# Will this change to a Trainium2 kernel pass its check?

The kernel runs 3 model parts in a row (pe, gru, lumina) on the 8 cores of one Trainium2 chip. It is written with Tile and Bass and kept as a source tree under src/, which a build step joins into one file. The check builds it, runs it in the instruction-level simulator with the race detector on, and compares the outputs with a reference. The source before the change passes.

## The change

~~~diff
--- a/src/gru/layer.py
+++ b/src/gru/layer.py
@@ -1,6 +1,7 @@
 from src.common import tables
 from src.common.lines import Batch
-from src.gru import load, output, steps
+from src.gru import load, output, state, steps
+from src.gru.config import KC
 def prefetch(k):
     up = k.up_done
     for items, mark in ((load.input_weights(k), up[0]), (load.recurrent_weights(k), up[3]), (load.output_weights(k), up[5])):
@@ -12,9 +13,18 @@
         k.pool.after(line, mark)
     load.small(k, batch)
     return batch
-def run(k, y, small, between=()):
-    sb = k.sb
-    g = steps.run(k, y, small, between)
+class Entry:
+    def __init__(self, k, small):
+        self.k, self.g, self.small, self.spread = k, steps.Steps(), small, None
+    def chunk(self, c, mark):
+        if c == 0:
+            steps.first_state(self.k, self.g, self.small)
+        if c < KC:
+            self.spread = state.spread_input(self.k, c, mark)
+        self.last = mark
+def run(k, entry, between=()):
+    sb, g = k.sb, entry.g
+    steps.run(k, g, entry.spread, entry.last, between)
     tables.use(k, tables.ATTENTION)
     late = output.rows(k, g, 4, 2, 0, [(k.dve, g.mul_n[5])], sb.g_y1[:, 1])
     return g, late, lambda: output.rows(k, g, 0, 4, 2, [(k.act, g.sig_z[5])], sb.g_y1[:, 0])
--- a/src/gru/state.py
+++ b/src/gru/state.py
@@ -1,14 +1,12 @@
 from src.common.names import P
 from src.gru.config import EACH, FIRST_BLOCK, KC, SEQ, STEPS
 BANK_A, BANK_B = 5, 6
-def spread_input(k, y):
-    nc, sb = k.nc, k.sb
-    k.dve.after(k.dve, y[KC - 1])
-    for c in range(KC):
-        src = sb.pe_y0[:, c, SEQ * FIRST_BLOCK : SEQ * (FIRST_BLOCK + STEPS)].rearrange("p (s b) -> p s b", b=SEQ)
-        dst = sb.g_xT[:, c].rearrange("p s (two b) -> p s two b", two=2)
-        inst = nc.vector.tensor_copy(dst, src.unsqueeze(2).broadcast_to([P, STEPS, 2, SEQ]))
-    return k.dve.mark(inst)
+def spread_input(k, c, mark):
+    sb = k.sb
+    src = sb.pe_y0[:, c, SEQ * FIRST_BLOCK : SEQ * (FIRST_BLOCK + STEPS)].rearrange("p (s b) -> p s b", b=SEQ)
+    dst = sb.g_xT[:, c].rearrange("p s (two b) -> p s two b", two=2)
+    k.dve.after(k.dve, mark)
+    return k.dve.mark(k.nc.vector.tensor_copy(dst, src.unsqueeze(2).broadcast_to([P, STEPS, 2, SEQ])))
 def compact(k, g, s):
     k.dve.after(k.act, g.heads[s + 1])
     k.dve.after(k.dve, g.tails[s + 1])
--- a/src/gru/steps.py
+++ b/src/gru/steps.py
@@ -21,12 +21,14 @@
             rhs = by_gate[:, cols, EACH * j : EACH * (j + 1)]
             inst = nc.tensor.matmul(out[32 * j : 32 * j + 32, 0:n], lhsT=k.sb.k_ones[0:1, 0:32], rhs=rhs, start=False, stop=True, skip_group_check=True)
     return k.pe.mark(inst)
-def input_part(k, g, s):
-    sb, x = k.sb, k.sb.g_xT[:, :, s]
+def input_r(k, g, s):
+    sb = k.sb
     k.pe.after(k.dve, g.mul_n.get(s - 2))
-    products(k, x, sb.g_w_in, "r", sb.bank(BANKS_A[s % 2]), True, sb.g_b_in[:, :])
+    products(k, sb.g_xT[:, :, s], sb.g_w_in, "r", sb.bank(BANKS_A[s % 2]), True, sb.g_b_in[:, :])
+def input_zn(k, g, s):
+    sb = k.sb
     k.pe.after(k.act, g.sig_z.get(s - 2))
-    return products(k, x, sb.g_w_in, "z n", sb.bank(BANKS_B[s % 2]), True, sb.g_b_in[:, :])
+    return products(k, sb.g_xT[:, :, s], sb.g_w_in, "z n", sb.bank(BANKS_B[s % 2]), True, sb.g_b_in[:, :])
 def keep_xn(k, g, s, mark):
     sb = k.sb
     k.act.after(k.pe, mark)
@@ -63,30 +65,31 @@
     g.new[s] = k.dve.mark(k.nc.vector.tensor_add(sb.g_h[:, (s + 1) % 2], sb.g_n[:, :], sb.g_u[:, :]))
     k.act.after(k.dve, g.new[s])
     k.dve.after(k.dve, g.new[s])
-def run(k, y, small, between):
-    nc, sb = k.nc, k.sb
-    g = Steps()
+def first_state(k, g, small):
     small.done(k.dve)
     small.done(k.pe)
-    first = k.dve.mark(nc.vector.tensor_copy(sb.g_h[:, 0], sb.g_hb[:, :]))
-    g.turned[0], g.heads[0], g.tails[0] = state.turn(k, 0, [(k.dve, y[7])])
-    spread = state.spread_input(k, y)
+    first = k.dve.mark(k.nc.vector.tensor_copy(k.sb.g_h[:, 0], k.sb.g_hb[:, :]))
+    g.turned[0], g.heads[0], g.tails[0] = state.turn(k, 0, [])
+    k.dve.after(k.dve, first)
+def run(k, g, spread, y_last, between):
     for i in range(2):
         k.stream.wait(k.pe, f"g_w_in{i}")
     k.pe.after(k.dve, spread)
-    k.dve.after(k.dve, first)
-    keep_xn(k, g, 0, input_part(k, g, 0))
+    k.pe.after(k.dve, y_last)
+    input_r(k, g, 0)
+    keep_xn(k, g, 0, input_zn(k, g, 0))
     for i in range(8):
         k.stream.wait(k.pe, f"g_w_back{i}")
     for s in range(STEPS):
         ready = gates(k, g, s, state_part(k, g, s))
         if s + 1 < STEPS:
-            mark = input_part(k, g, s + 1)
+            mark = input_zn(k, g, s + 1)
         if s < len(between):
             between[s]()
         g.turned[s + 1], g.heads[s + 1], g.tails[s + 1] = state.turn(k, s + 1, [(k.dve, ready)])
         keep_state(k, g, s)
         if s + 1 < STEPS:
+            input_r(k, g, s + 1)
             keep_xn(k, g, s + 1, mark)
         g.compact[s] = state.compact(k, g, s)
     return g
--- a/src/lumina/attention.py
+++ b/src/lumina/attention.py
@@ -10,7 +10,7 @@
     for h in range(HEADS):
         ps = sb.bank(BANKS_MAX[h])
         for t in range(TILES):
-            inst = nc.tensor.matmul(ps[:, t * TOKENS : (t + 1) * TOKENS], lhsT=sb.l_qa[0:64, h, t * P : (t + 1) * P], rhs=sb.l_ka[0:64, h], start=True, stop=True)
+            inst = nc.tensor.matmul(ps[:, t * TOKENS : (t + 1) * TOKENS], lhsT=sb.l_qa[:, h, t * P : (t + 1) * P], rhs=sb.l_ka[:, h], start=True, stop=True)
         k.dve.after(k.pe, k.pe.mark(inst))
         maxima[h] = k.dve.mark(nc.vector.reduce_max(out=sb.l_m2[:, 2 * h : 2 * h + 2], in_=ps.rearrange("p (t n) -> p t n", t=TILES), axis=AXIS.X))
     ring = softmax.Pass(BANK_ROWS)
@@ -20,7 +20,7 @@
         ps = sb.bank(BANKS_SCORE[h])
         k.pe.after(k.act, rows[h])
         for t in range(TILES):
-            inst = nc.tensor.matmul(ps[:, t * TOKENS : (t + 1) * TOKENS], lhsT=sb.l_ka[0:65, h, t * P : (t + 1) * P], rhs=sb.l_qa[0:65, h], start=True, stop=True)
+            inst = nc.tensor.matmul(ps[:, t * TOKENS : (t + 1) * TOKENS], lhsT=sb.l_ka[:, h, t * P : (t + 1) * P], rhs=sb.l_qa[:, h], start=True, stop=True)
         k.act.after(k.pe, k.pe.mark(inst))
         probs[h] = k.act.mark(nc.scalar.activation(out=sb.l_PT[:, h].rearrange("p t n -> p (t n)"), in_=ps, func=ACT.Exp, scale=SCALE))
     for h in range(HEADS):
--- a/src/lumina/enter.py
+++ b/src/lumina/enter.py
@@ -3,7 +3,7 @@
 from src.common.names import ALU, P
 from src.lumina import load, mod
 from src.lumina.config import EPS, KC, SHIFT_A, XC
-BANK_X, BANK_N, BANKS_ANGLES = 5, 6, (0, 1)
+BANK_X, BANK_N, BANKS_ANGLES = 5, 6, (4, 7)
 def turn(k, rows, mark, bank, out, copier):
     ps = k.sb.bank_bf(bank)[:, 0 : XC * 32]
     k.pe.after(*mark)
@@ -33,15 +33,21 @@
     k.pool.after(k.dve, turn(k, sb.l_n[0:32, :], (k.dve, n), BANK_N, sb.l_nT[:, :, :], k.dve))
     k.x.gather("nall", sb.l_nall[:, :, :, :].rearrange("p r c t -> p r (c t)"), sb.l_nT[:, :, :].rearrange("p c t -> p (c t)"), (k.pool, "mod"))
     return x
-def prepare(k):
-    nc, sb = k.nc, k.sb
+def load_angles(k):
     batch = Batch(k.tc, "l_angles")
+    k.pool.after(k.pe, k.down_done)
     load.angles(k, batch)
-    nc.vector.memset(sb.l_va[:, :, :, :], 1.0)
-    ones = k.dve.mark(nc.vector.memset(sb.l_ka[64:65, :, :], 1.0))
+    return batch
+def tables(k, batch):
+    sb = k.sb
     batch.done(k.pool)
     jobs = [(sb.l_angn[:, i], out[:, :].rearrange("p (c s b) -> p s c b", s=2, b=16)) for i, out in enumerate((sb.l_cosT, sb.l_sinT))]
-    return rope.tables(k, jobs, sb.l_angx, BANKS_ANGLES), ones
+    return rope.tables(k, jobs, sb.l_angx, BANKS_ANGLES)
+def blank(k):
+    nc, sb = k.nc, k.sb
+    nc.vector.memset(sb.l_qa[64:128, :, :], 0.0)
+    nc.vector.memset(sb.l_ka[64:128, :, :], 1.0)
+    return k.dve.mark(nc.vector.memset(sb.l_va[:, :, :, :], 1.0))
 def spread(k, gains):
     nc, sb = k.nc, k.sb
     k.x.arrived(k.dve, "nall")
--- a/src/lumina/layer.py
+++ b/src/lumina/layer.py
@@ -10,18 +10,21 @@
     def __init__(self, k):
         self.k, self.mark = k, None
         self.silu = mod.condition(k)
+        self.batch, self.angles = enter.load_angles(k), None
     def part(self, first, count):
         self.mark = mod.columns(self.k, self.silu, first, count)
         if first + count == 9:
             mod.send(self.k, self.mark)
-    def calls(self):
-        return [lambda: None, lambda: None] + [lambda i=i: self.part(3 * i, 3) for i in range(3)]
-def run(k, g, late, early, y1):
+    def turn_angles(self):
+        self.angles = enter.tables(self.k, self.batch)
+    def calls(self, first):
+        return [first, self.turn_angles] + [lambda i=i: self.part(3 * i, 3) for i in range(3)]
+def run(k, g, late, early, angles, y1):
     sb = k.sb
     x = enter.norm_and_send(k, g, late)
     y1.send(k, 64, 32, sb.g_y1[0:32, 1], (k.act, late))
     y1.send(k, 0, 64, sb.g_y1[0:64, 0], (k.act, early()))
-    angles, ones = enter.prepare(k)
+    ones = enter.blank(k)
     h = enter.spread(k, mod.gains(k))
     turns, v = project.run(k, h, angles, ones)
     mixed = attention.run(k, turns, v)
--- a/src/lumina/plan.py
+++ b/src/lumina/plan.py
@@ -20,10 +20,10 @@
     ("l_nT", L0 + 1536, (P, 6, 32), BF, "l_in", "l_in"),
     ("l_nall", L0 + 2304, (P, 8, 6, 32), BF, "gru_out", "l_in"),
     ("l_xT", L1, (P, 6, 32), BF, "l_in", "l_wo"),
-    ("l_angn", L1 + 384, (P, 2, 2, 32), BF, "l_in", "l_in"),
-    ("l_angx", L0 + 5376, (P, 8, 2, 32, 2), BF, "l_in", "l_in"),
-    ("l_cosT", L1 + 640, (P, 256), BF, "l_in", "l_qkv"),
-    ("l_sinT", L1 + 1152, (P, 256), BF, "l_in", "l_qkv"),
+    ("l_angx", W0 + 84480, (P, 8, 2, 32, 2), BF, "gru", "gru"),
+    ("l_angn", W0 + 86528, (P, 2, 2, 32), BF, "gru", "gru"),
+    ("l_cosT", W0 + 86784, (P, 256), BF, "gru", "l_qkv"),
+    ("l_sinT", W0 + 87296, (P, 256), BF, "gru", "l_qkv"),
     ("l_recv", V0, (P, 8, 384), BF, "l_in", "l_down"),
     ("l_h2all", V0 + 6144, (P, 8, 12, 32), BF, "l_in", "l_ff"),
     ("l_hT", V0 + 12288, (P, 12, 256), BF, "l_in", "l_qkv"),
--- a/src/pe/attention.py
+++ b/src/pe/attention.py
@@ -63,6 +63,7 @@
         for which in range(2):
             k.pe.after(p.turns[i, which].adder, p.turns[i, which].done)
     k.pe.after(k.dve, p.values[last])
+    k.pe.after(k.pool, p.blank)
     tables.use(k, tables.ATTENTION)
     for unit in max_units(k, s, 0):
         unit()
--- a/src/pe/first.py
+++ b/src/pe/first.py
@@ -4,23 +4,22 @@
 LAST = {3: 0, 7: 1, 9: 2}
 def blank(k):
     nc, sb = k.nc, k.sb
-    nc.vector.memset(sb.pe_va[:, :, 64:192], 1.0)
-    nc.vector.memset(sb.pe_qa[64:128, :, :], 0.0)
-    m = k.dve.mark(nc.vector.memset(sb.pe_ka[64:128, :, :], 0.0))
-    k.dve.after(k.dve, m)
-    return k.dve.mark(nc.vector.memset(sb.pe_ka[64:65, :, :], 1.0))
+    k.pool.chain(nc.gpsimd.memset(sb.pe_va[:, :, 64:192], 1.0))
+    k.pool.chain(nc.gpsimd.memset(sb.pe_qa[64:128, :, :], 0.0))
+    return k.pool.chain(nc.gpsimd.memset(sb.pe_ka[64:128, :, :], 1.0))
 def run(k, loads):
     sb = k.sb
     n, p = norm.Norm(), project.Chunks()
-    blank(k)
     loads.consts.done(k.pe)
+    loads.angles.done(k.pool)
+    jobs = [(sb.pe_angn[:, i, c[0] : c[0] + c[1]], columns(out, c)) for c in CHUNKS for i, out in enumerate((sb.pe_cosT, sb.pe_sinT))]
+    tables = rope.tables(k, jobs, sb.pe_angx, (4, 5))
     norm.stats(k, n, 0, loads.x[0])
     norm.rows(k, n, 0)
     norm.stats(k, n, 1, loads.x[1])
     norm.rows(k, n, 1)
     norm.scale(k, n, 0)
     norm.turn(k, n, 0, (0, 1))
-    scaled, bias = project.fold(k, loads.qkv, loads.early)
     marks = {}
     for t in range(2, TILES + 4):
         if t < TILES:
@@ -30,9 +29,7 @@
             norm.scale(k, n, t - 1)
             norm.turn(k, n, t - 1, (0, 1))
         if t == 3:
-            loads.angles.done(k.pool)
-            jobs = [(sb.pe_angn[:, i, c[0] : c[0] + c[1]], columns(out, c)) for c in CHUNKS for i, out in enumerate((sb.pe_cosT, sb.pe_sinT))]
-            tables = rope.tables(k, jobs, sb.pe_angx, (4, 5))
+            scaled, bias = project.fold(k, loads.qkv, loads.early)
         i = LAST.get(t - 3)
         if i is not None:
             project.turn(k, p, i, CHUNKS[i], tables, k.dve if i == 2 else k.pool)
@@ -41,6 +38,6 @@
         if i is not None:
             marks[i] = project.products(k, p, i, CHUNKS[i], [(k.act, n.copied[t - 1]), (k.dve, scaled)])
             project.raw(k, p, i, CHUNKS[i][3], marks[i])
-    k.norms = n
+    k.norms, p.blank = n, blank(k)
     return p
 
--- a/src/pe/layer.py
+++ b/src/pe/layer.py
@@ -12,12 +12,12 @@
         self.x = [Batch(tc, f"x{t}") for t in range(TILES)]
 def start(k):
     loads = Loads(k)
+    load.angles(k, loads.angles)
+    consts.load(k, loads.consts)
     load.x_tiles(k, loads.x)
+    vectors.load_early(k, loads.early)
+    load.projection_weights(k, loads.qkv)
     vectors.load_late(k, loads.late)
-    consts.load(k, loads.consts)
-    load.projection_weights(k, loads.qkv)
-    vectors.load_early(k, loads.early)
-    load.angles(k, loads.angles)
     return loads
 def run(k):
     nc, sb = k.nc, k.sb
@@ -38,9 +38,10 @@
     tables.use(k, tables.GELU)
     act, x2_mark = mlp.up(k, h2)
     tables.use(k, tables.GATES)
+    for line in (k.act, k.dve):
+        k.x.departed(line, k.x.sent)
     gru_layer.prefetch(k)
     lumina_layer.prefetch_early(k)
-    small = gru_layer.small_loads(k, [(k.pe, k.wo_done)])
-    y = mlp.down(k, act, x2_mark)
-    return y, mlp.rows(k, y), small
+    entry = gru_layer.Entry(k, gru_layer.small_loads(k, [(k.pe, k.wo_done)]))
+    return mlp.down(k, act, x2_mark, entry.chunk), entry
 
--- a/src/pe/mlp.py
+++ b/src/pe/mlp.py
@@ -23,7 +23,7 @@
     bias = sb.v_bdls[:, :].unsqueeze(2).broadcast_to([P, KC, OWN])
     k.dve.after(k.dve, ready)
     return act, k.dve.mark(nc.vector.tensor_tensor(out=sb.pe_x2[:, :, :], in0=sb.pe_x2[:, :, :], in1=bias, op=ALU.add))
-def down(k, act, x2_mark):
+def down(k, act, x2_mark, follow):
     nc, sb = k.nc, k.sb
     y = {}
     for m in range(KC):
@@ -42,6 +42,7 @@
         y[m] = k.dve.mark(
             nc.vector.scalar_tensor_tensor(out=sb.pe_y0[:, m], in0=ps, scalar=vectors.col(k, "pe_ls_m", m), in1=sb.pe_x2[:, m], op0=ALU.mult, op1=ALU.add)
         )
+        follow(m, y[m])
     k.down_done = k.pe.n
     return y
 def rows(k, y):
@@ -52,9 +53,8 @@
         nc.tensor.transpose(a[:, m * P : (m + 1) * P], sb.pe_y0[:, m, 0:P], sb.k_ident[:, :])
         inst = nc.tensor.transpose(b[:, m * P : (m + 1) * P], sb.pe_y0[:, m, P:OWN], sb.k_ident[:, :])
     turned = k.pe.mark(inst)
-    for line in (k.act, k.dve):
-        line.after(k.pe, turned)
-        k.x.departed(line, k.x.sent)
+    k.act.after(k.pe, turned)
+    k.dve.after(k.pe, turned)
     wide = k.act.mark(nc.scalar.copy(sb.pe_y0n[:, 0], a))
     return wide, k.dve.mark(nc.vector.tensor_copy(sb.pe_y0n[0:32, 1], b))
 
--- a/src/schedule.py
+++ b/src/schedule.py
@@ -2,18 +2,20 @@
 from src.gru import layer as gru
 from src.lumina import layer as lumina
 from src.pe import layer as pe
+from src.pe import mlp
 def run(k):
     sb = k.sb
     y0, y1, y2 = Rows(k, "y0", 160, 1024), Rows(k, "y1", 96, 768), Rows(k, "y2", 32, 1536)
-    with k.tc.tile_critical(name="pe"):
-        y, (wide, narrow), small = pe.run(k)
-        y0.send(k, 0, 128, sb.pe_y0n[:, 0], (k.act, wide))
-        y0.send(k, 128, 32, sb.pe_y0n[0:32, 1], (k.dve, narrow))
-    with k.tc.tile_critical(name="gru_lumina"):
+    with k.tc.tile_critical(name="trunk"):
+        y, entry = pe.run(k)
         lumina.prefetch_late(k)
         beside = lumina.Beside(k)
-        g, late, early = gru.run(k, y, small, beside.calls())
-        rows = lumina.run(k, g, late, early, y1)
+        def rows_of_y0():
+            wide, narrow = mlp.rows(k, y)
+            y0.send(k, 0, 128, sb.pe_y0n[:, 0], (k.act, wide))
+            y0.send(k, 128, 32, sb.pe_y0n[0:32, 1], (k.dve, narrow))
+        g, late, early = gru.run(k, entry, beside.calls(rows_of_y0))
+        rows = lumina.run(k, g, late, early, beside.angles, y1)
         y2.send(k, 0, 32, sb.l_yn[:, :], (k.act, rows))
         k.x.departed(k.pool, k.x.sent)
         for out in (y0, y1, y2):
~~~

## Review

The change moves the y0 row transposes into the GRU steps, merges two critical sections, moves angle tiles to W0 and moves memsets to the pool engine. Which files make up src/, so that each touched path can be opened?

~~~text
$ wc -l src/*
    1 src/NAME
  206 src/build.py
   29 src/common/arena.py
   30 src/common/consts.py
   26 src/common/exchange.py
   29 src/common/lines.py
    7 src/common/names.py
   38 src/common/norm.py
   19 src/common/results.py
   42 src/common/rope.py
   53 src/common/softmax.py
   23 src/common/stream.py
    6 src/common/tables.py
   60 src/common/vectors.py
    5 src/gru/config.py
   20 src/gru/layer.py
   18 src/gru/load.py
   21 src/gru/output.py
   23 src/gru/plan.py
   29 src/gru/state.py
   92 src/gru/steps.py
   40 src/lumina/attention.py
   10 src/lumina/config.py
   54 src/lumina/enter.py
   30 src/lumina/layer.py
   21 src/lumina/load.py
   51 src/lumina/mlp.py
   33 src/lumina/mod.py
   38 src/lumina/output.py
   56 src/lumina/plan.py
   62 src/lumina/project.py
   19 src/lumina/reduce.py
   35 src/main.py
   71 src/pe/attention.py
   13 src/pe/config.py
   45 src/pe/first.py
   45 src/pe/layer.py
   32 src/pe/load.py
   59 src/pe/mlp.py
   40 src/pe/norm.py
   48 src/pe/output.py
   45 src/pe/plan.py
   84 src/pe/project.py
   23 src/schedule.py
 1731 total
~~~

The listing shows 44 files. How do Line, Batch, after, mark, chain and done work in lines.py?

~~~text
$ grep -rnE . src/common/lines.py
1:class Line:
2:    def __init__(self, tc, engine, name):
3:        self.e, self.name = engine, name
4:        self.sem = tc.alloc_semaphore(f"line_{name}")
5:        self.n = 0
6:        self.seen = {}
7:    def mark(self, inst):
8:        inst.then_inc(self.sem, 1)
9:        self.n += 1
10:        return self.n
11:    def chain(self, inst):
12:        value = self.mark(inst)
13:        self.after(self, value)
14:        return value
15:    def after(self, line, value):
16:        if value and self.seen.get(line.name, 0) < value:
17:            self.e.wait_ge(line.sem, value)
18:            self.seen[line.name] = value
19:class Batch:
20:    def __init__(self, tc, name):
21:        self.name, self.sem, self.n = name, tc.alloc_semaphore(f"batch_{name}"), 0
22:    def load(self, engine, out, in_):
23:        engine.dma_start(out=out, in_=in_).then_inc(self.sem, 16)
24:        self.n += 16
25:        return self
26:    def done(self, line):
27:        if line.seen.get(self.name, 0) < self.n:
28:            line.e.wait_ge(self.sem, self.n)
29:            line.seen[self.name] = self.n
~~~

lines.py shows that Line.mark increments one semaphore per engine, chain makes the engine wait for itself, and Batch.done waits for all counted loads. Where do the plan rows of src/pe lie, and until which stage?

~~~text
$ grep -rnE . src/pe/plan.py
1:from src.common.names import BF, F32, P
2:W_QKV, W_O, W_UP, W_DN, A0 = 4096, 10240, 26624, 92160, 157696
3:X_TILES = W_DN + 45056
4:DN_HEAD = 20
5:ROWS = (
6:    ("w_qkv", W_QKV, (P, 3, 8, P), BF, "start", "qkv"),
7:    ("w_o", W_O, (P, 8, 1024), BF, "start", "wo"),
8:    ("w_up", W_UP, (P, 8, 8, 512), BF, "start", "up"),
9:    ("w_dn", W_DN, (P, DN_HEAD, 1024), BF, "start", "down"),
10:    ("w_dn_tail", W_DN + DN_HEAD * 2048, (P, 32 - DN_HEAD, 1024), BF, "att", "down"),
11:    ("pe_x", X_TILES, (P, 10, 1024), BF, "start", "qkv"),
12:    ("pe_hT", A0, (P, 8, 1280), BF, "start", "qkv"),
13:    ("pe_hn", A0 + 20480, (P, 2, 1024), BF, "start", "qkv"),
14:    ("pe_qb", A0 + 24576, (P, 2, 512), BF, "start", "qkv"),
15:    ("pe_t1", A0 + 26624, (P, 2, 512), BF, "start", "qkv"),
16:    ("pe_t2", W_DN + 40960, (P, 2, 512), BF, "start", "qkv"),
17:    ("pe_cvb", A0 + 28672, (P, P), F32, "start", "qkv"),
18:    ("pe_qa", A0 + 29184, (P, 2, 1280), BF, "start", "att"),
19:    ("pe_ka", A0 + 34304, (P, 2, 1280), BF, "start", "att"),
20:    ("pe_va", A0 + 39424, (P, 10, 256), BF, "start", "att"),
21:    ("pe_cosT", A0 + 44544, (P, 1280), BF, "start", "qkv"),
22:    ("pe_sinT", A0 + 47104, (P, 1280), BF, "start", "qkv"),
23:    ("pe_mixall", A0 + 49664, (P, 8, 160), BF, "start", "wo"),
24:    ("v_bqkv", A0 + 53504, (1, 3, P), BF, "start", "qkv"),
25:    ("pe_angn", A0 + 52224, (P, 2, 10, 32), BF, "start", "qkv"),
26:    ("pe_angx", W_DN + 43008, (P, 8, 2, 32, 2), BF, "start", "qkv"),
27:    ("pe_PT0", A0, (P, 10, 512), BF, "att", "att"),
28:    ("pe_PT1", A0 + 10240, (P, 10, 512), BF, "att", "att"),
29:    ("pe_m2", A0 + 20480, (P, 2, 8, 2), F32, "att", "att"),
30:    ("pe_m1", A0 + 20608, (P, 2, 8), F32, "att", "att"),
31:    ("pe_ln", A0 + 20672, (P, 512), F32, "att", "att"),
32:    ("pe_rl", A0 + 22720, (P, 512), F32, "att", "att"),
33:    ("pe_mix", A0 + 24768, (P, 8, 160), BF, "att", "wo"),
34:    ("pe_xo", A0 + 44544, (P, 2, 1024), BF, "att", "att"),
35:    ("pe_xT", A0 + 52224, (P, 8, 160), BF, "att", "wo"),
36:    ("pe_x2", A0, (P, 8, 160), F32, "wo", "down"),
37:    ("pe_x2b", A0 + 5120, (P, 8, 160), BF, "wo", "wo"),
38:    ("pe_c", A0 + 7680, (P, 8, 160), F32, "wo", "wo"),
39:    ("pe_sq", A0 + 12800, (P, 8, 160), BF, "wo", "wo"),
40:    ("pe_h2", A0 + 15360, (P, 8, 160), BF, "wo", "up"),
(45 lines in all)
~~~

The pe rows put A0 at 157696 and w_dn from 92160 until stage down, with pe_x, pe_t2 and pe_angx under w_dn_tail. Where do the lumina tiles lie, since the changed rows at W0 + 84480 share a region with others?

~~~text
$ grep -rnE '^    \("|^[A-Z].*=.*[0-9]' src/lumina/plan.py
3:W0 = 68608
4:V0 = 4096
5:L0, L1 = A0, A0 + 29184 + 18048
7:    ("l_w_qkv", W0, (P, 12, 576), BF, "down", "l_qkv"),
8:    ("l_w_o", W0 + 13824, (P, 2, 1536), BF, "down", "l_wo"),
9:    ("l_w_mod", W0 + 19968, (P, 12, 1152), BF, "gru", "gru"),
10:    ("l_w_gate", W0 + 47616, (P, 12, 512), BF, "gru", "l_ff"),
11:    ("l_w_up", W0 + 59904, (P, 12, 512), BF, "gru", "l_ff"),
12:    ("l_w_down", W0 + 72192, (P, 4, 1536), BF, "gru", "l_down"),
13:    ("l_silu", 3264, (P, 12), BF, "start", "gru"),
14:    ("l_modown", 3296, (P, 9), F32, "start", "gru"),
15:    ("l_mod", 3360, (P, 8, 9), F32, "start", "end"),
16:    ("l_g1", 3648, (P, 12), F32, "start", "end"),
17:    ("l_g2", 3712, (P, 12), F32, "start", "end"),
18:    ("l_th", 3776, (P, 12), F32, "start", "gru"),
19:    ("l_n", L0, (P, 768), BF, "l_in", "l_in"),
20:    ("l_nT", L0 + 1536, (P, 6, 32), BF, "l_in", "l_in"),
21:    ("l_nall", L0 + 2304, (P, 8, 6, 32), BF, "gru_out", "l_in"),
22:    ("l_xT", L1, (P, 6, 32), BF, "l_in", "l_wo"),
23:    ("l_angn", L1 + 384, (P, 2, 2, 32), BF, "l_in", "l_in"),
24:    ("l_angx", L0 + 5376, (P, 8, 2, 32, 2), BF, "l_in", "l_in"),
25:    ("l_cosT", L1 + 640, (P, 256), BF, "l_in", "l_qkv"),
26:    ("l_sinT", L1 + 1152, (P, 256), BF, "l_in", "l_qkv"),
27:    ("l_recv", V0, (P, 8, 384), BF, "l_in", "l_down"),
28:    ("l_h2all", V0 + 6144, (P, 8, 12, 32), BF, "l_in", "l_ff"),
29:    ("l_hT", V0 + 12288, (P, 12, 256), BF, "l_in", "l_qkv"),
30:    ("l_sq", V0 + 18432, (P, 3, 256), BF, "l_qkv", "l_qkv"),
31:    ("l_rs", V0 + 19968, (P, 3, 256), F32, "l_qkv", "l_qkv"),
32:    ("l_ln", V0 + 23040, (P, 3, 256), F32, "l_qkv", "l_qkv"),
33:    ("l_qg", V0 + 26112, (P, 3, 256), BF, "l_qkv", "l_qkv"),
34:    ("l_t1", V0 + 27648, (P, 3, 256), BF, "l_qkv", "l_qkv"),
35:    ("l_t2", V0 + 29184, (P, 3, 256), BF, "l_qkv", "l_qkv"),
36:    ("l_qa", V0 + 30720, (P, 3, 256), BF, "l_in", "l_att"),
37:    ("l_ka", V0 + 32256, (P, 3, 256), BF, "l_in", "l_att"),
38:    ("l_va", V0 + 33792, (P, 2, 3, 128), BF, "l_in", "l_att"),
39:    ("l_PT", V0 + 35328, (P, 3, 2, 256), BF, "l_att", "l_att"),
40:    ("l_lnr", V0 + 38400, (P, 2, 256), F32, "l_att", "l_att"),
41:    ("l_rl", V0 + 40448, (P, 2, 256), F32, "l_att", "l_att"),
42:    ("l_m2", V0 + 42496, (P, 6), F32, "l_att", "l_att"),
43:    ("l_mix", V0 + 42528, (P, 2, 256), BF, "l_att", "l_wo"),
(52 lines in all)
~~~

l_w_down ends at W0 + 72192 + 4*1536*2 = W0 + 84480, where the moved l_angx begins, and W0 + 87296 + 512 = W0 + 87808 is below A0. Hazards to check: the PSUM banks of state.turn against those of mlp.down; banks 4 and 7 of angles against the GRU banks; the transpose banks of y0. Which banks and waits does mlp.down have?

~~~text
$ cat -n src/pe/mlp.py | sed -n '1,59p'
1	from src.common import vectors
2	from src.common.names import ACT, ALU, P
3	from src.pe.config import HIDDEN, KC, OWN
4	from src.pe.plan import DN_HEAD
5	HC = HIDDEN // P
6	BANKS = (0, 1, 2, 3, 6, 7, 4, 5)
7	BANKS_ROWS = (6, 7)
8	def up(k, ready):
9	    nc, sb = k.nc, k.sb
10	    act = {}
11	    k.pe.after(k.dve, ready)
12	    for j in range(HC):
13	        ps = sb.bank(BANKS[j % 8])[:, 0:OWN]
14	        if j % 4 == 0:
15	            k.stream.wait(k.pe, f"w_up{j // 4}")
16	        k.pe.after(k.act, act.get(j - 8))
17	        for c in range(KC):
18	            inst = nc.tensor.matmul(ps, lhsT=sb.w_up[:, j // 4, c, (j % 4) * P : (j % 4 + 1) * P], rhs=sb.pe_h2[:, c], start=(c == 0), stop=(c == KC - 1))
19	        k.act.after(k.pe, k.pe.mark(inst))
20	        act[j] = k.act.mark(nc.scalar.activation(out=sb.pe_hid[:, j], in_=ps, func=ACT.Gelu_apprx_tanh, bias=vectors.col(k, "pe_b_up", j), scale=1.0))
21	        if j % 4 == 3:
22	            k.up_done[j // 4] = k.pe.n
23	    bias = sb.v_bdls[:, :].unsqueeze(2).broadcast_to([P, KC, OWN])
24	    k.dve.after(k.dve, ready)
25	    return act, k.dve.mark(nc.vector.tensor_tensor(out=sb.pe_x2[:, :, :], in0=sb.pe_x2[:, :, :], in1=bias, op=ALU.add))
26	def down(k, act, x2_mark):
27	    nc, sb = k.nc, k.sb
28	    y = {}
29	    for m in range(KC):
30	        ps = sb.bank(BANKS[m % 4])[:, 0:OWN]
31	        k.pe.after(k.act, act[24 + m % 4])
32	        k.pe.after(k.dve, y.get(m - 4))
33	        for j in range(HC):
34	            if m == 0:
35	                k.pe.after(k.act, act[j])
36	                if j % 4 == 0:
37	                    k.stream.wait(k.pe, f"w_dn{j // 4}")
38	            w = sb.w_dn[:, j] if j < DN_HEAD else sb.w_dn_tail[:, j - DN_HEAD]
39	            inst = nc.tensor.matmul(ps, lhsT=w[:, m * P : (m + 1) * P], rhs=sb.pe_hid[:, j], start=(j == 0), stop=(j == HC - 1))
40	        k.dve.after(k.pe, k.pe.mark(inst))
41	        k.dve.after(k.dve, x2_mark)
42	        y[m] = k.dve.mark(
43	            nc.vector.scalar_tensor_tensor(out=sb.pe_y0[:, m], in0=ps, scalar=vectors.col(k, "pe_ls_m", m), in1=sb.pe_x2[:, m], op0=ALU.mult, op1=ALU.add)
44	        )
45	    k.down_done = k.pe.n
46	    return y
47	def rows(k, y):
48	    nc, sb = k.nc, k.sb
49	    a, b = sb.bank_bf(BANKS_ROWS[0]), sb.bank_bf(BANKS_ROWS[1])[0:32]
50	    for m in range(KC):
51	        k.pe.after(k.dve, y[m])
52	        nc.tensor.transpose(a[:, m * P : (m + 1) * P], sb.pe_y0[:, m, 0:P], sb.k_ident[:, :])
53	        inst = nc.tensor.transpose(b[:, m * P : (m + 1) * P], sb.pe_y0[:, m, P:OWN], sb.k_ident[:, :])
54	    turned = k.pe.mark(inst)
55	    for line in (k.act, k.dve):
56	        line.after(k.pe, turned)
57	        k.x.departed(line, k.x.sent)
58	    wide = k.act.mark(nc.scalar.copy(sb.pe_y0n[:, 0], a))
59	    return wide, k.dve.mark(nc.vector.tensor_copy(sb.pe_y0n[0:32, 1], b))
~~~

mlp.down uses banks 0 to 3 and PE waits there for act[0] to act[31] at m = 0; rows at lines 49 to 59 transposes into banks 6 and 7 with waits on y only, then lets act read bank 6 and dve bank 7. Which banks and PE waits do the GRU steps have around between[0]?

~~~text
$ cat -n src/gru/steps.py | sed -n '1,80p'
1	from src.common.names import ACT, ALU
2	from src.gru import state
3	from src.gru.config import EACH, GROUPS, KC, STEPS
4	BANKS_A, BANKS_B = (0, 1), (2, 3)
5	GATES = {"r": slice(0, 1), "z": slice(1, 2), "r n": slice(0, 3, 2), "z n": slice(1, 3)}
6	class Steps:
7	    def __init__(self):
8	        self.sig_z, self.mul_n, self.copied, self.turned, self.heads, self.tails = {}, {}, {}, {}, {}, {}
9	        self.new, self.compact = {}, {}
10	def products(k, lhs, w, gates, out, start, bias=None):
11	    nc, cols = k.nc, GATES[gates]
12	    n = EACH * len(range(3)[cols])
13	    for c in range(KC):
14	        by_gate = w[:, c].rearrange("p (g n) -> p g n", g=3)
15	        for j in range(GROUPS):
16	            rhs = by_gate[:, cols, EACH * j : EACH * (j + 1)]
17	            inst = nc.tensor.matmul(out[32 * j : 32 * j + 32, 0:n], lhsT=lhs[:, c], rhs=rhs, start=start and c == 0, stop=c == KC - 1, skip_group_check=True)
18	    if bias is not None:
19	        by_gate = bias.rearrange("p (g n) -> p g n", g=3)
20	        for j in range(GROUPS):
21	            rhs = by_gate[:, cols, EACH * j : EACH * (j + 1)]
22	            inst = nc.tensor.matmul(out[32 * j : 32 * j + 32, 0:n], lhsT=k.sb.k_ones[0:1, 0:32], rhs=rhs, start=False, stop=True, skip_group_check=True)
23	    return k.pe.mark(inst)
24	def input_part(k, g, s):
25	    sb, x = k.sb, k.sb.g_xT[:, :, s]
26	    k.pe.after(k.dve, g.mul_n.get(s - 2))
27	    products(k, x, sb.g_w_in, "r", sb.bank(BANKS_A[s % 2]), True, sb.g_b_in[:, :])
28	    k.pe.after(k.act, g.sig_z.get(s - 2))
29	    return products(k, x, sb.g_w_in, "z n", sb.bank(BANKS_B[s % 2]), True, sb.g_b_in[:, :])
30	def keep_xn(k, g, s, mark):
31	    sb = k.sb
32	    k.act.after(k.pe, mark)
33	    k.act.after(k.dve, g.new.get(s - 2))
34	    g.copied[s] = k.act.mark(k.nc.scalar.copy(sb.g_xn[:, s % 2], sb.bank(BANKS_B[s % 2])[:, EACH : 2 * EACH]))
35	def state_part(k, g, s):
36	    sb, h = k.sb, k.sb.g_hT[:, :, s]
37	    k.pe.after(k.act, g.heads[s])
38	    k.pe.after(k.dve, g.tails[s])
39	    first = products(k, h, sb.g_w_back, "r n", sb.bank(BANKS_A[s % 2]), False)
40	    k.pe.after(k.act, g.copied[s])
41	    return first, products(k, h, sb.g_w_back, "z", sb.bank(BANKS_B[s % 2]), False)
42	def gates(k, g, s, marks):
43	    nc, sb = k.nc, k.sb
44	    a, b = sb.bank(BANKS_A[s % 2]), sb.bank(BANKS_B[s % 2])
45	    old = sb.g_h[:, s % 2]
46	    k.act.after(k.pe, marks[0])
47	    sig_r = k.act.mark(nc.scalar.activation(out=sb.g_r[:, :], in_=a[:, 0:EACH], func=ACT.Sigmoid))
48	    k.act.after(k.pe, marks[1])
49	    k.act.after(k.dve, g.new.get(s - 1))
50	    g.sig_z[s] = k.act.mark(nc.scalar.activation(out=sb.g_z[:, :], in_=b[:, 0:EACH], func=ACT.Sigmoid))
51	    k.dve.after(k.act, sig_r)
52	    g.mul_n[s] = k.dve.chain(nc.vector.tensor_mul(sb.g_t[:, :], sb.g_r[:, :], a[:, EACH : 2 * EACH]))
53	    k.act.after(k.dve, k.dve.mark(nc.vector.tensor_add(sb.g_t[:, :], sb.g_t[:, :], sb.g_xn[:, s % 2])))
54	    tanh = k.act.mark(nc.scalar.activation(out=sb.g_n[:, :], in_=sb.g_t[:, :], func=ACT.Tanh))
55	    k.dve.after(k.act, tanh)
56	    k.dve.chain(nc.vector.tensor_sub(sb.g_u[:, :], old, sb.g_n[:, :]))
57	    k.dve.after(k.act, g.sig_z[s])
58	    k.dve.chain(nc.vector.tensor_mul(sb.g_u[:, :], sb.g_u[:, :], sb.g_z[:, :]))
59	    k.dve.after(k.pe, g.turned[s])
60	    return k.dve.mark(nc.vector.tensor_add(sb.g_hb[:, :], sb.g_n[:, :], sb.g_u[:, :]))
61	def keep_state(k, g, s):
62	    sb = k.sb
63	    g.new[s] = k.dve.mark(k.nc.vector.tensor_add(sb.g_h[:, (s + 1) % 2], sb.g_n[:, :], sb.g_u[:, :]))
64	    k.act.after(k.dve, g.new[s])
65	    k.dve.after(k.dve, g.new[s])
66	def run(k, y, small, between):
67	    nc, sb = k.nc, k.sb
68	    g = Steps()
69	    small.done(k.dve)
70	    small.done(k.pe)
71	    first = k.dve.mark(nc.vector.tensor_copy(sb.g_h[:, 0], sb.g_hb[:, :]))
72	    g.turned[0], g.heads[0], g.tails[0] = state.turn(k, 0, [(k.dve, y[7])])
73	    spread = state.spread_input(k, y)
74	    for i in range(2):
75	        k.stream.wait(k.pe, f"g_w_in{i}")
76	    k.pe.after(k.dve, spread)
77	    k.dve.after(k.dve, first)
78	    keep_xn(k, g, 0, input_part(k, g, 0))
79	    for i in range(8):
80	        k.stream.wait(k.pe, f"g_w_back{i}")
~~~

In state.py, which banks does turn write, and which engines must have read bank 6 before the PE writes it again?

~~~text
$ cat -n src/gru/state.py | sed -n '1,29p'
1	from src.common.names import P
2	from src.gru.config import EACH, FIRST_BLOCK, KC, SEQ, STEPS
3	BANK_A, BANK_B = 5, 6
4	def spread_input(k, y):
5	    nc, sb = k.nc, k.sb
6	    k.dve.after(k.dve, y[KC - 1])
7	    for c in range(KC):
8	        src = sb.pe_y0[:, c, SEQ * FIRST_BLOCK : SEQ * (FIRST_BLOCK + STEPS)].rearrange("p (s b) -> p s b", b=SEQ)
9	        dst = sb.g_xT[:, c].rearrange("p s (two b) -> p s two b", two=2)
10	        inst = nc.vector.tensor_copy(dst, src.unsqueeze(2).broadcast_to([P, STEPS, 2, SEQ]))
11	    return k.dve.mark(inst)
12	def compact(k, g, s):
13	    k.dve.after(k.act, g.heads[s + 1])
14	    k.dve.after(k.dve, g.tails[s + 1])
15	    return k.dve.mark(k.nc.vector.tensor_copy(k.sb.g_hC[:, :, s], k.sb.g_hT[:, :, s + 1, 0:SEQ]))
16	def turn(k, s, ready):
17	    nc, sb = k.nc, k.sb
18	    a, b = sb.bank_bf(BANK_A)[:, 0:P], sb.bank_bf(BANK_B)[:, 0:P]
19	    for line, mark in ready:
20	        k.pe.after(line, mark)
21	    first = k.pe.mark(nc.tensor.transpose(a, sb.g_hb[:, 0:P], sb.k_ident[:, :]))
22	    nc.tensor.transpose(b[0:64], sb.g_hb[:, P:EACH], sb.k_ident[:, :])
23	    second = k.pe.mark(nc.tensor.transpose(b[64:128], sb.g_hb[:, P:EACH], sb.k_ident[:, :]))
24	    k.act.after(k.pe, first)
25	    head = k.act.mark(nc.scalar.copy(sb.g_hT[:, 0:4, s], a.rearrange("p (j b) -> p j b", b=32)))
26	    tail = b.rearrange("p (pair odd b) -> p pair odd b", odd=2, b=32)
27	    k.dve.after(k.pe, second)
28	    nc.vector.tensor_copy(sb.g_hT[0:64, 4:6, s], tail[0:64, :, 0])
29	    return second, head, k.dve.mark(nc.vector.tensor_copy(sb.g_hT[64:128, 4:6, s], tail[64:128, :, 1]))
~~~

turn in state.py writes banks 5 and 6 (lines 3, 18 to 23) after its dve mark, and mlp.rows lets act read bank 6; state_part waits heads and tails but after turn. Does Rows.send in results.py put a wait on PE or act that would order the wide copy before turn(1)?

~~~text
$ grep -rnE . src/common/results.py
1:from src.common.names import BF, CORES
2:class Rows:
3:    def __init__(self, k, name, rows, width):
4:        self.name, self.pieces = name, []
5:        self.buf = k.nc.dram_tensor(f"rows_{name}", [CORES, rows, width], BF)
6:    def send(self, k, at, n, src, ready):
7:        key = f"{self.name}_{at}"
8:        k.pool.after(*ready)
9:        k.x.send(key, self.buf[:, at : at + n, :], src, repeat="R p f -> S R p f")
10:        self.pieces.append(key)
11:    def arrived(self, k, line):
12:        for key in self.pieces:
13:            k.x.arrived(line, key)
14:        line.e.clobber_nop([line.e.lower_ap(self.buf[:, :, :])])
15:    def store(self, k, out, blocks, first):
16:        n = CORES * 16
17:        dst = out[first * n : (first + blocks) * n, :].rearrange("(i c b) d -> c i (b d)", c=CORES, b=16)
18:        src = self.buf[:, 16 * first : 16 * (first + blocks), :].rearrange("c (i b) d -> c i (b d)", b=16)
19:        k.nc.sync.dma_start(out=dst, in_=src)
~~~

Lines 7 to 10 of results.py wait on pool only and hand the rows to k.x.send, so no PE wait is set there. Does exchange.py add waits on other engines, and what do send, departed and sent count?

~~~text
$ grep -rnE . src/common/exchange.py
1:class Exchange:
2:    def __init__(self, tc, nc):
3:        self.tc, self.nc = tc, nc
4:        self.left, self.sent = tc.alloc_semaphore("exchange_left"), 0
5:        self.came = {}
6:    def send(self, key, dst, src, behind=None, **pattern):
7:        if behind:
8:            self.arrived(*behind)
9:        sem = self.tc.alloc_semaphore(f"came_{key}")
10:        self.nc.gpsimd.remote_dma_broadcast_einops(dst, src, sem, self.left, **pattern)
11:        self.sent += self.nc.gpsimd.remote_dma_broadcast_local_sem_inc
12:        self.came[key] = (sem, 16)
13:        return self.sent
14:    def gather(self, key, dst, src, behind=None):
15:        return self.send(key, dst, src, behind, repeat="R p f -> S p R f")
16:    def scatter(self, key, dst, src, behind=None):
17:        return self.send(key, dst, src, behind, rearrange="R p S f -> S p R f")
18:    def arrived(self, line, key):
19:        sem, value = self.came[key]
20:        if line.seen.get(key, 0) < value:
21:            line.e.wait_ge(sem, value)
22:            line.seen[key] = value
23:    def departed(self, line, sent):
24:        if line.seen.get("left", 0) < sent:
25:            line.e.wait_ge(self.left, sent)
26:            line.seen["left"] = sent
~~~

exchange.py shows gpsimd sending and no PE wait, so turn(1) writes bank 6 with no wait on the act copy wide. Can the wait be hidden elsewhere: does tile_critical add synchronisation, or does the docs text say that raw tensors inside it are left to manual semaphores?

~~~text
$ grep -rnE tile_critical docs
(library or docs, not printed)
~~~

02-tile.md line 118 says that Tile puts no waits of its own between the instructions in a critical section's body, those of one engine included, so the bank 6 write stays unordered unless code orders it. So bank 6 weighs most. What does docs/ say of how the detector judges PSUM accesses?

~~~text
$ grep -rnE '[Rr]ace (condition )?detect.*|detects? (data )?races|unordered access' docs
(library or docs, not printed)
~~~

02-psum.md line 206 shows that the detector reports unordered accesses of two engines to one PSUM bank and quadrant whatever their bytes. Which engine issues lumina load.angles, which now waits on pool for down_done?

~~~text
$ grep -rnE 'def |load\(|gpsimd|sync' src/lumina/load.py
1:def rows(k, name):
3:def projection_weights(k):
11:def mod_weights(k):
14:def mlp_weights(k):
19:def angles(k, batch):
21:        batch.load(k.nc.gpsimd, k.sb.l_angn[:, i], k.ins[name][:, :].rearrange("(t p) d -> p t d", p=128))
~~~

lumina/load.py line 21 loads l_angn from gpsimd, the queue of pool, so the down_done wait stands ahead of it on that engine. An open risk is bank 6. Does the check on the changed kernel report the unordered PE write in state.turn against the act copy in mlp.rows?

## Verdict

1. The change moves mlp.rows from before the GRU to between[0], so PE transposes pe_y0 into banks 6 and 7 (mlp.py lines 7 and 49 to 53) after gates(0) and before turn(1).
2. Bank 6 is also BANK_B of state.turn (state.py lines 3 and 18). Before, turn(0) followed rows, and a section boundary stood between them.
3. Now act copies bank 6 into pe_y0n (mark wide), and PE goes on to turn(1), whose one wait is dve ready. That mark comes from gates(0), needs only act marks up to tanh, and precedes wide. Rows.send makes pool wait, and Exchange.send, called there without behind, waits for no arrival. PE waits for heads[1] in state_part(1), after the write at state.py lines 22 and 23. Nothing orders PE's write behind act's read.
4. Bank 7 is closed: tails[1] follows narrow on dve, and state_part(1) waits for it before the angle tables.
5. Other hazards: the l_angx to l_sinT bytes lie between l_w_down's end and A0, in w_dn_tail, freed by down_done, and the angle load is on gpsimd behind down_done. Turn(0) follows the act[0] to act[31] waits. pe/attention.py and lumina/attention.py were not opened and stay open.
6. By 02-psum.md line 206 the detector reports unordered accesses of two engines to one bank and quadrant, so a data race is the likely outcome.

Forecast: data race.

## The check

~~~text
tile_stack_pe_gru_lumina.py: 42 modules, 1589 lines
E   concourse.bass_interp.WorkerRaceCondition: Worker process crashed during simulation: 1 (exit code 1), 2 (exit code 1), 3 (exit code 1), 4 (exit code 1), 5 (exit code 1), 6 (exit code 1), 7 (exit code 1), 8 (exit code 1)
E   Worker 1 raised bass_rust.PsumBankConflict: PSUM bank conflict (core 0): Activation READ(psum_banks) and the earlier DVE READ(psum_banks) both use PSUM bank 6, partitions 0-31, and nothing orders them: the earlier instruction is DVE instruction #169 and engine Activation is only synchronized with DVE instructions through #164. Two engines may not access one 2048-byte PSUM bank within the same 32-partition quadrant at the same time, reads included and whether or not their bytes overlap (here partitions 0-63 on DVE and 0-127 on Activation): the bank is one single-ported RAM per partition and the hardware does not arbitrate. On trn2 the NEFF runs to completion and NRT reports TRAINIUM_NC_ERROR_TYPE_PSUM_COLLISION (NRT_EXEC_COMPLETED_WITH_ERR, code 1004), a colliding read can return corrupted data and a colliding Activation or DVE write is mostly dropped; measured for every pairing of a PE write, an Activation read or write and a DVE read or write in one block, clean across quadrants and across banks. Order the two with a semaphore wait, or put them on different banks. (neuron-cc's s
E   Prior Instruction I-2607 : DVE TensorCopy wait:S[line_pe]>=262 out=[dt.bfloat16@timed_kernel/g_hT_160_set+928:[[1344, 64], [224, 2], [1, 32]]] in=[dt.bfloat16@psum_banks_set+6144:[[8192, 64], [64, 2], [1, 32]]]  layer=timed_kernel
E   Current Instruction I-2594 : ACT TensorCopy wait:S[line_pe]>=260 out=[dt.bfloat16@timed_kernel/pe_y0n_154_set:[[2048, 128], [1, 1024]]] in=[dt.bfloat16@psum_banks_set+6144:[[8192, 128], [1, 1024]]]  update:S[line_act]++1 layer=timed_kernel
E   Prior READ AP: PhysicalAccessPattern(ap=[[8192, 64], [64, 2], [1, 32]], offset=6144, dtype=dt.bfloat16, dynamic_ap_info=None, memref='psum_banks', memsetref='psum_banks_set', shape_register=None, bass_ap=None)
E   Current READ AP: PhysicalAccessPattern(ap=[[8192, 128], [1, 1024]], offset=6144, dtype=dt.bfloat16, dynamic_ap_info=None, memref='psum_banks', memsetref='psum_banks_set', shape_register=None, bass_ap=None)
E   Prior Instruction Traceback:
E     File "test_sim_stack_pe_gru_lumina.py", line 1161, in test_tile_stack_pe_gru_lumina
E       _rtest()
E     File "test_sim_stack_pe_gru_lumina.py", line 867, in test_tile_stack_pe_gru_lumina
E       _ret = tile_stack_pe_gru_lumina_kernel(tc, ins, outs)
E     File "src/main.py:35, in tile_stack_pe_gru_lumina_kernel
E       schedule__run(k)
E     File "src/schedule.py:17, in schedule__run
E       g, late, early = gru_layer__run(k, entry, beside.calls(rows_of_y0))
E     File "src/gru/layer.py:27, in gru_layer__run
E       gru_steps__run(k, g, entry.spread, entry.last, between)
E     File "src/gru/steps.py:89, in gru_steps__run
E       g.turned[s + 1], g.heads[s + 1], g.tails[s + 1] = gru_state__turn(k, s + 1, [(k.dve, ready)])
E     File "src/gru/state.py:26, in gru_state__turn
E       nc.vector.tensor_copy(sb.g_hT[0:64, 4:6, s], tail[0:64, :, 0])
E   Current Instruction Traceback:
E     File "test_sim_stack_pe_gru_lumina.py", line 1161, in test_tile_stack_pe_gru_lumina
E       _rtest()
E     File "test_sim_stack_pe_gru_lumina.py", line 867, in test_tile_stack_pe_gru_lumina
E       _ret = tile_stack_pe_gru_lumina_kernel(tc, ins, outs)
E     File "src/main.py:35, in tile_stack_pe_gru_lumina_kernel
E       schedule__run(k)
E     File "src/schedule.py:17, in schedule__run
E       g, late, early = gru_layer__run(k, entry, beside.calls(rows_of_y0))
E     File "src/gru/layer.py:27, in gru_layer__run
E       gru_steps__run(k, g, entry.spread, entry.last, between)
E     File "src/gru/steps.py:88, in gru_steps__run
E       between[s]()
E     File "src/schedule.py:14, in rows_of_y0
E       wide, narrow = pe_mlp__rows(k, y)
E     File "src/pe/mlp.py:58, in pe_mlp__rows
E       wide = k.act.mark(nc.scalar.copy(sb.pe_y0n[:, 0], a))
E   (The other workers' errors are in this exception's `raised`, and on stderr.)
1 failed
~~~

## Finding the cause

The check names act's copy in mlp.rows against dve's tail copy of turn(1), both on bank 6, with nothing between them. Which banks are set across src/, so that a bank free during between[0] can take the wide rows?

~~~text
$ grep -rnE 'BANK[A-Z_, ]*=|BANKS_ROWS|BANKS_ANGLES|\(4, 5\)' src
src/pe/first.py:16:    tables = rope.tables(k, jobs, sb.pe_angx, (4, 5))
src/pe/output.py:4:BANKS = (0, 1, 2, 3)
src/pe/output.py:5:BANKS_NORM = (4, 5)
src/pe/mlp.py:6:BANKS = (0, 1, 2, 3, 6, 7, 4, 5)
src/pe/mlp.py:7:BANKS_ROWS = (6, 7)
src/pe/mlp.py:50:    a, b = sb.bank_bf(BANKS_ROWS[0]), sb.bank_bf(BANKS_ROWS[1])[0:32]
src/pe/project.py:4:BANK_Q, BANK_K, BANKS_TURN, BANKS_V = 2, 3, (4, 5), (6, 7)
src/pe/attention.py:5:BANKS_MAX, BANKS_SCORE, BANKS_OUT = (0, 2), (4, 5), (6, 7)
src/gru/state.py:3:BANK_A, BANK_B = 5, 6
src/gru/steps.py:4:BANKS_A, BANKS_B = (0, 1), (2, 3)
src/common/arena.py:3:BANK = 512
src/lumina/output.py:5:BANKS, BANK_SUM, BANKS_NORM = (0, 1, 2, 6), 7, (3, 4)
src/lumina/mlp.py:4:BANKS_GATE, BANKS_UP, BANKS_DOWN, BANK_SUM, BANK_ROWS = (0, 2), (1, 6), (3, 4, 5, 7), 0, 1
src/lumina/project.py:4:BANKS_MEAN, BANKS_V = (3, 4, 5), (6, 7)
src/lumina/mod.py:4:BANK = 7
src/lumina/enter.py:6:BANK_X, BANK_N, BANKS_ANGLES = 5, 6, (4, 7)
src/lumina/enter.py:45:    return rope.tables(k, jobs, sb.l_angx, BANKS_ANGLES)
src/lumina/attention.py:4:BANKS_MAX, BANK_ROWS, BANKS_SCORE, BANKS_OUT = (3, 4, 5), (6, 7), (0, 1, 2), (3, 4, 5)
~~~

The list shows bank 4 used by the angles at enter.py line 6 in step 1, and by no GRU constant listed, so it can take the wide rows. In lumina/project.py, who waits for ones, now that it covers l_qa and l_ka rows 64 to 127?

~~~text
$ grep -rnE 'ones|angles|l_qa|l_ka|l_va|def ' src/lumina/project.py
6:def packs(sb):
9:        ("lumina_gq", [(low, sb.l_qa[0:64, 0]), (high, sb.l_qa[0:64, 1])]),
10:        ("lumina_gk", [(low, sb.l_ka[0:64, 0]), (high, sb.l_ka[0:64, 1])]),
11:        ("lumina_gqk", [(low, sb.l_qa[0:64, 2]), (high, sb.l_ka[0:64, 2])]),
13:def product(k, i, h):
24:def head_norm(k, i, raw, square, gain):
33:def values(k, t, h):
42:        inst = nc.scalar.copy(sb.l_va[:, t, head, at : at + 64], ps[:, 64 * head : 64 * head + 64])
44:def run(k, h, tables, ones):
54:    k.act.after(k.dve, ones)
~~~

In lumina/project.py, line 54 has act wait for the dve mark ones. In lumina/attention.py, which marks order the row writes and the products over 128 partitions behind those memsets?

~~~text
$ cat -n src/lumina/attention.py | sed -n '1,40p'
1	from src.common import softmax
2	from src.common.names import ACT, AXIS, P
3	from src.lumina.config import HEADS, SCALE, TILES, TOKENS
4	BANKS_MAX, BANK_ROWS, BANKS_SCORE, BANKS_OUT = (3, 4, 5), (6, 7), (0, 1, 2), (3, 4, 5)
5	def run(k, turns, v):
6	    nc, sb = k.nc, k.sb
7	    maxima, rows, probs, done = {}, {}, {}, {}
8	    k.pe.after(k.dve, turns[2].done)
9	    k.pe.after(k.act, v)
10	    for h in range(HEADS):
11	        ps = sb.bank(BANKS_MAX[h])
12	        for t in range(TILES):
13	            inst = nc.tensor.matmul(ps[:, t * TOKENS : (t + 1) * TOKENS], lhsT=sb.l_qa[:, h, t * P : (t + 1) * P], rhs=sb.l_ka[:, h], start=True, stop=True)
14	        k.dve.after(k.pe, k.pe.mark(inst))
15	        maxima[h] = k.dve.mark(nc.vector.reduce_max(out=sb.l_m2[:, 2 * h : 2 * h + 2], in_=ps.rearrange("p (t n) -> p t n", t=TILES), axis=AXIS.X))
16	    ring = softmax.Pass(BANK_ROWS)
17	    for h in range(HEADS):
18	        rows[h] = softmax.max_rows(k, sb.l_m2[:, 2 * h : 2 * h + 2], maxima[h], TILES, ring, sb.l_qa[64:65, h])
19	    for h in range(HEADS):
20	        ps = sb.bank(BANKS_SCORE[h])
21	        k.pe.after(k.act, rows[h])
22	        for t in range(TILES):
23	            inst = nc.tensor.matmul(ps[:, t * TOKENS : (t + 1) * TOKENS], lhsT=sb.l_ka[:, h, t * P : (t + 1) * P], rhs=sb.l_qa[:, h], start=True, stop=True)
24	        k.act.after(k.pe, k.pe.mark(inst))
25	        probs[h] = k.act.mark(nc.scalar.activation(out=sb.l_PT[:, h].rearrange("p t n -> p (t n)"), in_=ps, func=ACT.Exp, scale=SCALE))
26	    for h in range(HEADS):
27	        k.pe.after(k.dve, maxima[h])
28	        for t in range(TILES):
29	            done[h] = softmax.value_unit(k, sb.bank(BANKS_OUT[h])[:, 0:TOKENS], sb.l_va[:, t, h], sb.l_PT[:, h, t], probs[h], t == 0, t == TILES - 1)
30	    mixed = {}
31	    for group in ((0, 1), (2,)):
32	        outs = [(BANKS_OUT[h], done[h], h == 1) for h in group]
33	        slot = group[0] // 2
34	        m = softmax.inverse_sums(k, outs, TOKENS, sb.l_lnr[:, slot], sb.l_rl[:, slot], (k.dve, None))
35	        k.dve.after(k.act, m)
36	        for h in group:
37	            mine = slice(64 * (h % 2), 64 * (h % 2) + 64)
38	            k.dve.after(k.pe, done[h])
39	            mixed[h] = k.dve.mark(nc.vector.tensor_mul(sb.l_mix[mine, h // 2], sb.bank(BANKS_OUT[h])[mine, 0:TOKENS], sb.l_rl[mine, slot]))
40	    return mixed
~~~

In lumina/attention.py, PE waits for turns[2].done and v (lines 8 and 9) before the first products, and for rows[h] (line 21) before the score products. In pe/attention.py, does a reader of pe_va or a writer of row 64 of pe_qa stand before the new wait on p.blank?

~~~text
$ cat -n src/pe/attention.py | sed -n '1,72p'
1	from src.common import softmax, tables
2	from src.common.names import AXIS, P
3	from src.pe.config import CHUNKS, SCALE, TILES
4	PIECES = ((0, 640), (640, 640))
5	BANKS_MAX, BANKS_SCORE, BANKS_OUT = (0, 2), (4, 5), (6, 7)
6	class State:
7	    def __init__(self):
8	        self.max_ring, self.score_ring = softmax.Pass(BANKS_MAX), softmax.Pass(BANKS_SCORE)
9	        self.rows, self.max_done, self.weighed, self.divided = {}, {}, {}, {}
10	def max_units(k, s, j):
11	    sb, nc = k.sb, k.nc
12	    _, _, t0, n, _, _ = CHUNKS[j]
13	    tiles = n // P
14	    def unit(h, t, i):
15	        q = sb.pe_qa[:, h, t0 + t * P : t0 + (t + 1) * P]
16	        k0, width = PIECES[i]
17	        softmax.max_unit(k, s.max_ring, q, sb.pe_ka[:, h], k0, width, sb.pe_m2[:, j % 2, h * 4 + t, i : i + 1])
18	    def finish():
19	        k.dve.after(*s.max_ring.read[s.max_ring.count - 1])
20	        for h in range(2):
21	            m = sb.pe_m1[:, j % 2, 4 * h : 4 * h + tiles]
22	            mark = k.dve.mark(nc.vector.reduce_max(out=m, in_=sb.pe_m2[:, j % 2, 4 * h : 4 * h + tiles], axis=AXIS.X))
23	            s.rows[j, h] = softmax.max_rows(k, m, mark, tiles, s.max_ring, sb.pe_qa[64:65, h, t0 : t0 + n])
24	    units = [lambda h=h, t=t, i=i: unit(h, t, i) for h in range(2) for t in range(tiles) for i in range(2)]
25	    return units + [finish]
26	def weigh(k, s, j, beside):
27	    sb, nc = k.sb, k.nc
28	    _, _, t0, n, each, own = CHUNKS[j]
29	    probs = (sb.pe_PT0, sb.pe_PT1)
30	    units = [(t, h) for t in range(TILES) for h in range(2)]
31	    scored, beside = {}, list(beside)
32	    for i in range(len(units) + 2):
33	        if i < len(units):
34	            t, h = units[i]
35	            k.pe.after(k.act, s.rows[j, h])
36	            free = (k.pe, s.weighed.get((j - 1, t, h)))
37	            scored[i] = softmax.score_unit(k, s.score_ring, sb.pe_qa[:, h, t0 : t0 + n], sb.pe_ka[:, h, t * P : (t + 1) * P], n, SCALE, probs[h][:, t, 0:n], free)
38	        if beside:
39	            beside.pop(0)()
40	        if i >= 2:
41	            t, h = units[i - 2]
42	            if t == 0:
43	                k.pe.after(k.dve, s.divided.get((j - 1, h)))
44	            s.weighed[j, t, h] = softmax.value_unit(k, sb.bank(BANKS_OUT[h])[:, 0:n], sb.pe_va[:, t, h * P : h * P + P], probs[h][:, t, 0:n], scored[i - 2], t == 0, t == TILES - 1)
45	    for rest in beside:
46	        rest()
47	    last = TILES - 1
48	    outs = [(BANKS_OUT[h], s.weighed[j, last, h], h == 1) for h in range(2)]
49	    inverse = softmax.inverse_sums(k, outs, n, sb.pe_ln, sb.pe_rl, (k.dve, s.divided.get((j - 1, 1))))
50	    k.dve.after(k.act, inverse)
51	    for h in range(2):
52	        mine = slice(64 * h, 64 * h + 64)
53	        k.dve.after(k.pe, s.weighed[j, last, h])
54	        src = sb.bank(BANKS_OUT[h])[mine, 0:n].rearrange("p (c w) -> p c w", w=each)
55	        rec = sb.pe_rl[mine, 0:n].rearrange("p (c w) -> p c w", w=each)
56	        s.divided[j, h] = k.dve.mark(nc.vector.tensor_mul(sb.pe_mix[mine, :, own : own + each], src, rec))
57	    k.pool.after(k.dve, s.divided[j, 1])
58	    k.x.scatter(f"mix{j}", sb.pe_mixall[:, :, own : own + each], sb.pe_mix[:, :, own : own + each])
59	def run(k, p):
60	    s = State()
61	    last = len(CHUNKS) - 1
62	    for i in range(len(CHUNKS)):
63	        for which in range(2):
64	            k.pe.after(p.turns[i, which].adder, p.turns[i, which].done)
65	    k.pe.after(k.dve, p.values[last])
66	    k.pe.after(k.pool, p.blank)
67	    tables.use(k, tables.ATTENTION)
68	    for unit in max_units(k, s, 0):
69	        unit()
70	    for j in range(len(CHUNKS)):
71	        weigh(k, s, j, max_units(k, s, j + 1) if j + 1 < len(CHUNKS) else ())
72	    return s
~~~

In pe/attention.py the p.blank wait precedes the products; lumina/project.py line 54 has act wait for ones, and lumina/attention.py line 8 has PE wait for dve turns[2].done. No second fault shows on those lines. Do the y0 rows in banks 4 and 7 clear the conflict on bank 6?

PsumBankConflict names the act copy at src/pe/mlp.py line 58 and the dve tail copy at src/gru/state.py line 26, both reads of bank 6, with nothing between them. BANKS_ROWS = (6, 7) puts the wide rows in bank 6, which is also BANK_B of state.turn. The change in schedule.py hands mlp.rows to the GRU as between[0], so rows comes right before turn(1). PE waits in turn(1) for ready alone, a mark that gates(0) made before wide, so PE may also write bank 6 (lines 22 and 23 of state.py as listed before the change) before act has read it. Bank 4 is idle in step 0; the angle tables take it in step 1, after state_part(1) has made PE wait for heads[1], which act marks after wide.

~~~diff
--- a/src/pe/mlp.py
+++ b/src/pe/mlp.py
@@ -4,7 +4,7 @@
 from src.pe.plan import DN_HEAD
 HC = HIDDEN // P
 BANKS = (0, 1, 2, 3, 6, 7, 4, 5)
-BANKS_ROWS = (6, 7)
+BANKS_ROWS = (4, 7)
 def up(k, ready):
     nc, sb = k.nc, k.sb
     act = {}
~~~

The kernel likely passes. The wide rows go to bank 4, last read by act in mlp.up under waits that mlp.down makes PE take, and next written by the angle tables after heads[1]; bank 6 then belongs to state.turn alone during the steps.

~~~text
tile_stack_pe_gru_lumina.py: 42 modules, 1589 lines
Relative error of output 0 in the simulator: 2.944e-03
Relative error of output 1 in the simulator: 3.911e-03
Relative error of output 2 in the simulator: 4.379e-03
1 passed
~~~

## Why

The change in src/schedule.py hands mlp.rows to the GRU steps as between[0], just before state.turn(1). BANKS_ROWS = (6, 7) in src/pe/mlp.py put the wide y0 rows in PSUM bank 6, which is also BANK_B in src/gru/state.py. Act's copy wide and dve's tail copy in turn(1) both read bank 6; each waits for PE transposes, and dve's copy does not wait for wide. The first run raised PsumBankConflict on these two reads. The printed message names no PE write to bank 6, so the runs do not isolate that pair. With BANKS_ROWS = (4, 7) as the only edit, the check passed.

Sharing bank 6 between mlp.rows and state.turn passed with rows in the section before the GRU and failed with rows inside step 0, where moving the wide rows to bank 4 passed.

Read before the verdict: src/pe/mlp.py:1-59, src/gru/steps.py:1-80, src/gru/state.py:1-29.
